# Will this change to a Trainium2 kernel pass its check?

The kernel runs 3 model parts in a row (vith, minicpm2, bitnet) on the 8 cores of one Trainium2 chip. It is written with Tile and Bass and kept as a source tree under src/, which a build step joins into one file. The check builds it, runs it in the instruction-level simulator with the race detector on, and compares the outputs with a reference. The source before the change passes.

## The change

~~~diff
--- a/src/bitnet/mlp.py
+++ b/src/bitnet/mlp.py
@@ -10,7 +10,7 @@
     ready = relayout.spread(k, sb["b_ht"][:], sb["b_hall"][:])
     yield
     ps = k.bank(GATE_BANK, SEQS, HIDDEN)
-    v = product.run(k, ps, sb["b_ht"], sb["b_wgate"], ready)
+    v = yield from product.run(k, ps, sb["b_ht"], sb["b_wgate"], ready)
     wait(nc.scalar, k.pe, v)
     v = k.act.mark(nc.scalar.activation(relu, ps, FN.Relu))
     wait(nc.scalar, k.act, v)
@@ -20,7 +20,7 @@
 def up(k):
     nc, sb = k.nc, k.sb
     ps = k.bank(UP_BANK, SEQS, HIDDEN)
-    v = product.run(k, ps, sb["b_ht"], sb["b_wup"])
+    v = yield from product.run(k, ps, sb["b_ht"], sb["b_wup"])
     wait(nc.vector, k.pe, v)
     v = k.dve.mark(nc.vector.tensor_tensor(sb["b_hid"][:], sb["b_relu"][:], ps, op=ALU.mult))
     turned = k.bank16(TURN_BANK, HID, HID_TILES * SEQS)
--- a/src/bitnet/oproj.py
+++ b/src/bitnet/oproj.py
@@ -9,7 +9,7 @@
     ready = relayout.spread(k, sb["b_ht"][:], sb["b_hall"][:])
     yield
     ps = k.bank(BANK, SEQS, OUT_COLS)
-    v = product.run(k, ps, sb["b_ht"], sb["b_wo"], ready)
+    v = yield from product.run(k, ps, sb["b_ht"], sb["b_wo"], ready)
     wait(nc.scalar, k.pe, v)
     v = k.act.mark(nc.scalar.copy(sb["b_y"][:], ps))
     wait(nc.vector, k.act, v)
--- a/src/bitnet/product.py
+++ b/src/bitnet/product.py
@@ -1,10 +1,12 @@
 from src.bitnet.config import TILES
 from src.common.section import wait
-def run(k, ps, x, w, ready=None):
+def run(k, ps, x, w, ready=None, every=5):
     pe = k.nc.tensor
     for t in range(TILES):
         if ready and t in ready:
             wait(pe, *ready[t])
         mm = pe.matmul(ps, lhsT=x[:, t, :], rhs=w[:, t, :], start=t == 0, stop=t == TILES - 1)
+        if t % every == every - 1 and t < TILES - 1:
+            yield
     return k.pe.mark(mm)
 
--- a/src/bitnet/qkv.py
+++ b/src/bitnet/qkv.py
@@ -8,7 +8,7 @@
     ready = relayout.spread(k, sb["b_ht"][:], sb["b_hall"][:])
     yield
     ps = k.bank(BANK, SEQS, QKV)
-    v = product.run(k, ps, sb["b_ht"], sb["b_wqkv"], ready)
+    v = yield from product.run(k, ps, sb["b_ht"], sb["b_wqkv"], ready)
     wait(nc.vector, k.pe, v)
     v = k.dve.mark(nc.vector.tensor_copy(sb["b_qkv"][:, 0:Q_COLS], ps[:, 0:Q_COLS]))
     wait(nc.scalar, k.dve, v)
--- a/src/bitnet/rope.py
+++ b/src/bitnet/rope.py
@@ -17,14 +17,12 @@
     v = k.pe.mark(nc.tensor.matmul(rot, lhsT=sb["b_rot"][:], rhs=sb["b_t"][:, 0:turned, :], start=True, stop=True))
     wait(nc.vector, k.pe, v)
     v = k.dve.mark(nc.vector.tensor_scalar(sb["b_q"][:].rearrange("p s n -> p (s n)"), rot[:, 0:COLS], SCALE, None, op0=ALU.mult))
-    wait(nc.scalar, k.dve, v)
-    v = k.act.mark(nc.scalar.copy(sb["b_k"][:].rearrange("p s n -> p (s n)"), rot[:, COLS:]))
-    wait(nc.vector, k.act, v)
+    v = k.dve.mark(nc.vector.tensor_copy(sb["b_k"][:].rearrange("p s n -> p (s n)"), rot[:, COLS:]))
+    wait(nc.vector, k.dve, v)
     k.dve.mark(nc.vector.tensor_tensor(columns(sb["b_prod"][:]), by_pair(sb["b_q"][:]), each_group(sb["b_k"][:]), op=ALU.mult))
     k.finish(
         pe=[TURN_BANK, ROT_BANK, "b_mine", "ident", "b_rot", "b_t"],
         dve=[TURN_BANK, ROT_BANK, "b_t", "b_q", "b_k", "b_prod"],
-        act=[ROT_BANK, "b_k"],
     )
     yield
 
--- a/src/bitnet/scores.py
+++ b/src/bitnet/scores.py
@@ -1,48 +1,72 @@
-from src.bitnet.config import COLS, HALF, PAST
+from src.bitnet.config import HALF, PAST
 from src.bitnet.views import by_pair, half, pairs
-from src.common.hw import FN, X, ALU
+from src.common.hw import ALU, FN, X
 from src.common.section import wait
-KEY_BANK, ROW_BANK, TURN_BANK = 2, 0, 1
+KEY_BANKS, ROW_BANKS, TURN_BANKS = (2, 4), (0, 5), (1, 6)
+class _Half:
+    def __init__(self, k, i):
+        self.k, self.i, self.cols = k, i, half(i)
+        self.st = k.bank(KEY_BANKS[i], 128, HALF)
+        self.rows = k.bank(ROW_BANKS[i], HALF, PAST + 1)
+        self.turned = k.bank16(TURN_BANKS[i], 128, HALF)
+        self.new = k.bank16(TURN_BANKS[i], 1, HALF, col0=512)
+        self.p = k.sb["b_p"][:, i, 0 : PAST + 1]
+        self.stat = k.sb["b_stat"][:, 3 * i : 3 * i + 3]
+    def score(self):
+        k, q = self.k, by_pair(self.k.sb["b_q"][:])
+        for pair, b, h, c in pairs()[self.i * 30 : self.i * 30 + 30]:
+            c -= self.i * HALF
+            mm = k.nc.tensor.matmul(self.st[:, c : c + 4], lhsT=k.sb["b_kt"][:, pair, :], rhs=q[:, b, h, :], start=True, stop=True)
+        self.scored = k.pe.mark(mm)
+    def keep(self):
+        wait(self.k.nc.vector, self.k.pe, self.scored)
+        self.kept = self.k.dve.mark(self.k.nc.vector.tensor_copy(self.k.sb["b_st"][:, self.cols], self.st))
+    def turn(self):
+        k, pe = self.k, self.k.nc.tensor
+        pe.matmul(self.rows[:, PAST : PAST + 1], lhsT=k.sb["b_prod"][:, self.cols], rhs=k.sb["one32"][:], start=True, stop=True)
+        wait(pe, k.dve, self.kept)
+        self.in_rows = k.pe.mark(pe.transpose(self.rows[:, 0:PAST], k.sb["b_st"][:, self.cols], k.sb["ident32"][:]))
+    def softmax(self):
+        k, dve, act, stat = self.k, self.k.nc.vector, self.k.nc.scalar, self.stat
+        wait(dve, k.pe, self.in_rows)
+        v = k.dve.mark(dve.reduce_max(stat[:, 0:1], self.rows, axis=X, negate=True))
+        wait(act, k.dve, v)
+        self.exped = k.act.mark(act.activation(self.p, self.rows, FN.Exp, bias=stat[:, 0:1], accum_out=stat[:, 1:2]))
+    def scale(self):
+        k, dve, stat = self.k, self.k.nc.vector, self.stat
+        wait(dve, k.act, self.exped)
+        wait(dve, k.dve, k.dve.mark(dve.reciprocal(stat[:, 2:3], stat[:, 1:2])))
+        self.scaled = k.dve.mark(dve.tensor_scalar(self.p, self.p, stat[:, 2:3], None, op0=ALU.mult))
+    def turn_back(self):
+        k, pe, ident = self.k, self.k.nc.tensor, self.k.sb["ident"][0:HALF, 0:HALF]
+        wait(pe, k.dve, self.scaled)
+        pe.transpose(self.turned, self.p[:, 0:PAST], ident)
+        v = k.pe.mark(pe.transpose(self.new, self.p[:, PAST : PAST + 1], ident))
+        wait(k.nc.scalar, k.pe, v)
+        v = k.act.mark(k.nc.scalar.copy(k.sb["b_pn"][:, self.cols], self.new))
+        wait(k.nc.vector, k.act, v)
+        k.dve.mark(k.nc.vector.tensor_copy(k.sb["b_pt"][:, self.cols], self.turned))
 def run(k):
-    nc, sb = k.nc, k.sb
-    pe, dve, act = nc.tensor, nc.vector, nc.scalar
-    st = k.bank(KEY_BANK, 128, COLS)
-    q = by_pair(sb["b_q"][:])
-    for pair, b, h, c in pairs():
-        mm = pe.matmul(st[:, c : c + 4], lhsT=sb["b_kt"][:, pair, :], rhs=q[:, b, h, :], start=True, stop=True)
-    wait(dve, k.pe, k.pe.mark(mm))
-    kept = [k.dve.mark(dve.tensor_copy(sb["b_st"][:, half(i)], st[:, half(i)])) for i in range(2)]
+    first, second = _Half(k, 0), _Half(k, 1)
+    first.score()
+    first.keep()
+    second.score()
+    second.keep()
+    first.turn()
+    first.softmax()
+    second.turn()
+    second.softmax()
     yield
-    rows = k.bank(ROW_BANK, HALF, 2 * (PAST + 1)).rearrange("p (i s) -> p i s", i=2)
-    for i in range(2):
-        pe.matmul(rows[:, i, PAST : PAST + 1], lhsT=sb["b_prod"][:, half(i)], rhs=sb["one32"][:], start=True, stop=True)
-        wait(pe, k.dve, kept[i])
-        tr = pe.transpose(rows[:, i, 0:PAST], sb["b_st"][:, half(i)], sb["ident32"][:])
-    v = k.pe.mark(tr)
-    p, stat = sb["b_p"][:, :, 0 : PAST + 1], sb["b_stat"]
-    wait(dve, k.pe, v)
-    v = k.dve.mark(dve.reduce_max(stat[:, 0:2], rows, axis=X, negate=True))
-    wait(act, k.dve, v)
-    exped = [k.act.mark(act.activation(p[:, i, :], rows[:, i, :], FN.Exp, bias=stat[:, i : i + 1], accum_out=stat[:, 2 + i : 3 + i])) for i in range(2)]
+    first.scale()
+    first.turn_back()
     yield
-    new, turned = k.bank16(TURN_BANK, 1, COLS, col0=512), k.bank16(TURN_BANK, 128, COLS)
-    for i in range(2):
-        wait(dve, k.act, exped[i])
-        wait(dve, k.dve, k.dve.mark(dve.reciprocal(stat[:, 4 + i : 5 + i], stat[:, 2 + i : 3 + i])))
-        v = k.dve.mark(dve.tensor_scalar(p[:, i, :], p[:, i, :], stat[:, 4 + i : 5 + i], None, op0=ALU.mult))
-        wait(pe, k.dve, v)
-        pe.transpose(turned[:, half(i)], p[:, i, 0:PAST], sb["ident"][0:HALF, 0:HALF])
-        tr = pe.transpose(new[:, half(i)], p[:, i, PAST : PAST + 1], sb["ident"][0:HALF, 0:HALF])
-    v = k.pe.mark(tr)
-    wait(act, k.pe, v)
-    v = k.act.mark(act.copy(sb["b_pn"][:], new))
-    wait(dve, k.act, v)
-    k.dve.mark(dve.tensor_copy(sb["b_pt"][:], turned))
-    banks = (KEY_BANK, ROW_BANK, TURN_BANK)
+    second.scale()
+    second.turn_back()
+    banks = (*KEY_BANKS, *ROW_BANKS, *TURN_BANKS)
     k.finish(
         pe=[*banks, "b_kt", "b_q", "b_prod", "one32", "b_st", "ident32", "ident", "b_p"],
         dve=[*banks, "b_st", "b_stat", "b_p", "b_pt"],
-        act=[ROW_BANK, TURN_BANK, "b_p", "b_stat", "b_pn"],
+        act=[*ROW_BANKS, *TURN_BANKS, "b_p", "b_stat", "b_pn"],
     )
     yield
 
--- a/src/minicpm2/attention.py
+++ b/src/minicpm2/attention.py
@@ -35,7 +35,7 @@
         mixes[len(units) - 1] = _mix(k, part, j)
     if 2 in heads:
         k.dve.mark(k.nc.vector.memset(sb[f"m_mix2{n}"][64:128, :], 0.0))
-    yield from attention.run(k, units, sb["m_p"], sb["m_stat"], mixes, by_act=lambda u: u % 3 != 2)
+    yield from attention.run(k, units, sb["m_p"], sb["m_stat"], mixes, by_act=lambda u: u % 2 == 0)
     banks, names = attention.banks(units), [f"m_pt{n}", "m_p", "m_stat"]
     k.finish(
         pe=[*banks, *names, *(["m_q01"] if set(heads) - {2} else []), *(["m_kq"] if set(heads) - {1} else []), *(["m_k2"] if set(heads) - {0} else []), "m_v", "ident", "causal"],
--- a/src/schedule.py
+++ b/src/schedule.py
@@ -106,8 +106,7 @@
     m_oproj.share(k, B)
     weave(k, "m_downc", m_mlp.down(k, C), (stream.beside(2), 0, 1))
     m_oproj.share(k, C)
-    weave(k, "b_gate", b_mlp.gate(k), (stream.beside(4), 0, 1))
-    weave(k, "m_norm2b", m_norms.second(k, B))
+    weave(k, "b_gate", b_mlp.gate(k), (m_norms.second(k, B), 1, 1), (stream.beside(4), 0, 1))
     m_norms.share(k, B)
     weave(k, "b_up", b_mlp.up(k), (stream.beside(4), 0, 1))
     b_mlp.share(k)
@@ -115,12 +114,11 @@
     m_output.to_dram(k, A)
     k.stage = "tail"
     weave(k, "m_gateb", m_mlp.gate_up(k, B, every=12), (m_output.finish(k, C), 1, 1))
-    weave(k, "m_rowsc", m_output.turn(k, C, (6, 7)))
+    weave(k, "m_downb", m_mlp.down(k, B), (m_output.turn(k, C, (6, 7)), 0, 1))
+    m_oproj.share(k, B)
     m_output.store(k, C)
     weave(k, "b_down", b_down.run(k))
     b_down.store(k)
-    weave(k, "m_downb", m_mlp.down(k, B))
-    m_oproj.share(k, B)
     m_output.to_dram(k, C)
     weave(k, "m_finb", m_output.finish(k, B))
     weave(k, "m_rowsb", m_output.turn(k, B, (6, 7)))
--- a/src/vith/attention.py
+++ b/src/vith/attention.py
@@ -20,7 +20,7 @@
         for j in range(HEADS)
         for i in range(2)
     ]
-    yield from attention.run(k, units, sb["v_p"], sb["v_stat"], {1: mix(0), 3: mix(1)}, by_act=lambda u: u != 1)
+    yield from attention.run(k, units, sb["v_p"], sb["v_stat"], {1: mix(0), 3: mix(1)}, by_act=lambda u: u % 2 == 0)
     banks, names = attention.banks(units), [f"v_pt{part.name}", "v_p", "v_stat"]
     k.finish(pe=[*banks, *names, "v_q", "v_k", "v_v", "ident"], act=[*banks, *names], dve=[*banks, *names, f"v_mix{part.name}"])
     yield
~~~

## Review

The diff turns product.run into a generator, splits scores.run into halves on six PSUM banks, and reorders weaves in schedule.py. Starting from the schedule.py hunks: which sections are woven together, and which share calls follow them?

~~~text
$ cat -n src/schedule.py | sed -n '60,135p'
60	    k.stage = "m_ab"
61	    weave(k, "m_qkva", warm(k, 3, 1, 8), (m_qkv.run(k, A), 0, 1), (m_norms.keep_input(k, A), 0, 1))
62	    weave(k, "m_attna", m_attention.run(k, A), (m_qkv.run(k, B), 0, 1), (stream.beside(5), 0, 1))
63	    weave(k, "m_oproja", m_oproj.run(k, A))
64	    m_oproj.share(k, A)
65	    weave(k, "m_firstc", _v1_to_m(k), (stream.beside(2), 0, 1), (m_norms.keep_input(k, B), 3, 1))
66	    m_norms.share(k, C)
67	    weave(k, "m_norm2a", m_norms.second(k, A), (m_norms.keep_input(k, C), 2, 1))
68	    m_norms.share(k, A)
69	    weave(k, "m_qkvc", m_qkv.run(k, C), (v_output.turn(k, V0, (6, 7)), 0, 1), (stream.beside(6), 0, 1))
70	    v_output.store(k, V0)
71	    weave(k, "m_gatea", m_mlp.gate_up(k, A, every=12, lag=1), (m_attention.run(k, C, (0,)), 0, 1))
72	    weave(k, "m_downa", m_mlp.down(k, A), (m_attention.run(k, C, (1,)), 0, 1))
73	    m_oproj.share(k, A)
74	    weave(k, "m_attnc2", m_attention.run(k, C, (2,)), (v_output.turn(k, V1, (0, 1)), 0, 1))
75	    v_output.store(k, V1)
76	    k.stage = "m_c"
77	    weave(k, "b_first", _a_to_bitnet(k))
78	    b_norms.share(k)
79	    weave(k, "m_oprojc", m_oproj.run(k, C))
80	    m_oproj.share(k, C)
81	    weave(k, "m_attnb0", m_attention.run(k, B, (0, 1)), (m_output.turn(k, A, (0, 1)), 3, 1))
82	def _a_to_bitnet(k):
83	    yield from m_output.finish(k, A)
84	    yield from b_norms.first(k, k.dve.count)
85	def _bitnet(k, stream):
86	    k.stage = "b_attn"
87	    weave(k, "b_qkv", b_qkv.run(k))
88	    b_qkv.share(k)
89	    weave(k, "m_norm2c", m_norms.second(k, C), (b_norms.keep_input(k), 1, 1))
90	    m_norms.share(k, C)
91	    b_norms.slices(k)
92	    m_output.store(k, A)
93	    weave(k, "m_attnb2", m_attention.run(k, B, (2,)), (stream.beside(5), 0, 1))
94	    weave(k, "b_rope", b_rope.run(k), (warm(k, 3, 3, 2), 0, 1))
95	    weave(k, "b_scores", b_scores.run(k), (warm(k, 3, 3, 2), 0, 1))
96	    weave(k, "b_mix", b_mix.run(k))
97	    b_mix.share(k)
98	    k.stage = "b_oproj"
99	    weave(k, "m_gatec0", m_mlp.gate_up(k, C, 0, 2, every=12), (stream.beside(4), 0, 1))
100	    weave(k, "b_oproj", b_oproj.run(k))
101	    b_oproj.share(k)
102	    weave(k, "m_gatec1", m_mlp.gate_up(k, C, 2, 4, every=12), (stream.beside(4), 0, 1))
103	    k.stage = "b_mlp"
104	    weave(k, "b_norm2", b_norms.second(k), (m_oproj.run(k, B), 0, 1))
105	    b_norms.share(k)
106	    m_oproj.share(k, B)
107	    weave(k, "m_downc", m_mlp.down(k, C), (stream.beside(2), 0, 1))
108	    m_oproj.share(k, C)
109	    weave(k, "b_gate", b_mlp.gate(k), (stream.beside(4), 0, 1))
110	    weave(k, "m_norm2b", m_norms.second(k, B))
111	    m_norms.share(k, B)
112	    weave(k, "b_up", b_mlp.up(k), (stream.beside(4), 0, 1))
113	    b_mlp.share(k)
114	    v_output.to_dram(k)
115	    m_output.to_dram(k, A)
116	    k.stage = "tail"
117	    weave(k, "m_gateb", m_mlp.gate_up(k, B, every=12), (m_output.finish(k, C), 1, 1))
118	    weave(k, "m_rowsc", m_output.turn(k, C, (6, 7)))
119	    m_output.store(k, C)
120	    weave(k, "b_down", b_down.run(k))
121	    b_down.store(k)
122	    weave(k, "m_downb", m_mlp.down(k, B))
123	    m_oproj.share(k, B)
124	    m_output.to_dram(k, C)
125	    weave(k, "m_finb", m_output.finish(k, B))
126	    weave(k, "m_rowsb", m_output.turn(k, B, (6, 7)))
127	    m_output.store_last(k, B)
128	def run(k, stream):
129	    k.stage = "start"
130	    _start(k, stream)
131	    _vith(k, stream)
132	    _minicpm2(k, stream)
133	    _bitnet(k, stream)
~~~

The lines show the weave lists and order but not the meaning of the numbers: b_gate is to be woven with m_norms.second for B, m_downb with m_output.turn for C on (6, 7), and b_scores with warm at 3. Which PSUM bank constants does each section declare, and where are weave and finish defined?

~~~text
$ grep -rnE 'BANKS?\b.*=|BANK, .*=|product\.run|def (weave|warm|second|finish|bank|bank16|run|turn|banks|beside|share|mark|wait)\b' src
src/minicpm2/output.py:5:def finish(k, part):
src/minicpm2/output.py:7:    yield from residual.add(k, k.sb[f"m_x{n}"][:], k.sb[f"m_rs{n}"][:], norm.BANK, scale=DAMP, copy16=k.sb[f"m_y{n}"][:], keep=False)
src/minicpm2/output.py:8:def turn(k, part, banks):
src/minicpm2/tables.py:17:def turn(k):
src/minicpm2/mlp.py:6:BANKS = (0, 1)
src/minicpm2/mlp.py:35:    k.finish(pe=[*BANKS, "m_wgate", "m_wup", f"m_hall{n}"], act=[*BANKS, "m_gate"], dve=[*BANKS, "m_gate", f"m_hid{n}"])
src/minicpm2/attention.py:27:def run(k, part, heads=range(HEADS)):
src/minicpm2/qkv.py:37:def run(k, part):
src/minicpm2/norms.py:8:def share(k, part):
src/minicpm2/norms.py:20:def second(k, part):
src/minicpm2/norms.py:23:    x_at, _ = yield from residual.add(k, x, sb[f"m_rs{n}"][:], norm.BANK, scale=DAMP)
src/minicpm2/oproj.py:3:BANKS = (0, 1)
src/minicpm2/oproj.py:4:def run(k, part):
src/minicpm2/oproj.py:12:def share(k, part):
src/schedule.py:128:def run(k, stream):
src/common/norm.py:3:BANK, STAT_BANK = 2, 7
src/common/norm.py:40:    k.finish(pe=[STAT_BANK, "ones", *k.named(x16)], dve=[STAT_BANK, f"nm_xg_{tag}", *k.named(x, gain)], act=[f"nm_sq_{tag}", f"nm_xg_{tag}"])
src/common/norm.py:66:    row, ps = k.sb[f"nm_row_{tag}"][:, 0:n], k.bank(STAT_BANK, 128, n, col0=256)
src/common/norm.py:78:    k.finish(pe=[STAT_BANK, "ones", f"nm_sq_{tag}"], act=[STAT_BANK, "eps", f"nm_row_{tag}"], dve=[f"nm_row_{tag}", f"nm_xg_{tag}", *k.named(out, *([bias] if bias is not None else []))])
src/common/section.py:6:    def mark(self, inst):
src/common/section.py:10:def wait(engine, line, count):
src/common/section.py:33:def weave(k, name, main, *others):
src/common/stream.py:39:    def beside(self, count):
src/common/rows.py:2:def turn(k, out, y, banks):
src/common/vectors.py:29:def turn(k, bank):
src/common/attention.py:3:S_BANKS, T_BANKS = (3, 4, 5), (6, 7)
src/common/attention.py:5:def banks(units):
src/common/attention.py:10:def run(k, units, p_ring, stat, mixes, by_act):
src/common/attention.py:31:    def turn(u):
src/common/attention.py:46:        src = k.bank16(T_BANKS[u % 2], 128, len(unit.starts) * unit.rows).rearrange("p (c n) -> p c n", n=unit.rows)
src/common/matmul.py:25:def warm(k, bank, steps, count):
src/common/kernel.py:9:    def bank(self, i, rows, cols, row0=0, col0=0):
src/common/kernel.py:11:    def bank16(self, i, rows, cols, row0=0, col0=0):
src/common/kernel.py:14:    def finish(self, **used):
src/vith/output.py:6:def finish(k, part):
src/vith/output.py:8:    yield from residual.add(k, k.sb[f"v_x{n}"][:], k.sb[f"v_rs{n}"][:], norm.BANK, copy16=k.sb[f"v_y{n}"][:], keep=False)
src/vith/output.py:9:def turn(k, part, banks):
src/vith/mlp.py:7:BANKS = (0, 1)
src/vith/mlp.py:8:def up(k, part, lo=0, hi=HID_TILES, banks=BANKS, lag=0):
src/vith/attention.py:5:def run(k, part):
(82 lines in all)
~~~

Printed: norm.BANK is 2, STAT_BANK 7, attention S_BANKS (3, 4, 5) and T_BANKS (6, 7), minicpm2 mlp BANKS (0, 1); the list was cut at 40 of 82, so bitnet banks and product.run callers remain unseen. src/common/section.py defines mark, wait and weave: how do they order engines, and what does a weave do at its end?

~~~text
$ cat -n src/common/section.py | sed -n '1,60p'
1	from contextlib import contextmanager
2	SETS = 3
3	class Line:
4	    def __init__(self, tc, name):
5	        self.sem, self.count = tc.alloc_semaphore(name), 0
6	    def mark(self, inst):
7	        inst.then_inc(self.sem, 1)
8	        self.count += 1
9	        return self.count
10	def wait(engine, line, count):
11	    if count:
12	        engine.wait_ge(line.sem, count)
13	class Lines:
14	    def __init__(self, tc):
15	        self.sets = [{n: Line(tc, f"{n}{i}") for n in ("pe", "act", "dve", "pool")} for i in range(SETS)]
16	        self.turn = 0
17	    def next(self):
18	        self.turn += 1
19	        lines = self.sets[self.turn % SETS]
20	        for line in lines.values():
21	            line.count = 0
22	        return lines
23	@contextmanager
24	def section(k, name):
25	    lines = k.lines.next()
26	    k.pe, k.act, k.dve, k.pool = (lines[n] for n in ("pe", "act", "dve", "pool"))
27	    k.done = {}
28	    with k.tc.tile_critical(name=name, done=k.done):
29	        yield
30	        for line in lines.values():
31	            if line.count:
32	                k.done.setdefault((line.sem, line.count), [])
33	def weave(k, name, main, *others):
34	    with section(k, name):
35	        for i, _ in enumerate(main):
36	            for stage, first, every in others:
37	                if i >= first and (i - first) % every == 0:
38	                    next(stage, None)
39	        for stage, _, _ in others:
40	            for _ in stage:
41	                pass
~~~

The printed list also names src/common/attention.py as the code behind the by_act hunks in minicpm2 and vith: which engine does by_act select, which waits guard the p ring, the stat tile and the T_BANKS, and do those waits depend on the u % 3 or u % 2 pattern?

~~~text
$ cat -n src/common/attention.py | sed -n '1,75p'
1	from src.common.hw import ALU, FN, X
2	from src.common.section import wait
3	S_BANKS, T_BANKS = (3, 4, 5), (6, 7)
4	RING = 3
5	def banks(units):
6	    return (*S_BANKS[: len(units)], *T_BANKS[: len(units)])
7	class Unit:
8	    def __init__(self, rows, keys, score, starts, store):
9	        self.rows, self.keys, self.score, self.starts, self.store = rows, keys, score, starts, store
10	def run(k, units, p_ring, stat, mixes, by_act):
11	    pe, dve, act = k.nc.tensor, k.nc.vector, k.nc.scalar
12	    n = len(units)
13	    scored, peaked, exped, normed, turned, stored = ({} for _ in range(6))
14	    free = {}
15	    ident = k.sb["ident"]
16	    def score(u):
17	        unit = units[u]
18	        if u - 3 in exped:
19	            wait(pe, k.act, exped[u - 3])
20	        scored[u] = k.pe.mark(unit.score(k.bank(S_BANKS[u % 3], unit.rows, unit.keys)))
21	    def peak(u):
22	        unit, st = units[u], stat[0 : units[u].rows, u, :]
23	        ps = k.bank(S_BANKS[u % 3], unit.rows, unit.keys)
24	        wait(dve, k.pe, scored[u])
25	        peaked[u] = k.dve.mark(dve.reduce_max(st[:, 0:1], ps, axis=X, negate=True))
26	        wait(act, k.dve, peaked[u])
27	        if u - RING in turned:
28	            wait(act, k.pe, turned[u - RING])
29	        p = p_ring[0 : unit.rows, u % RING, 0 : unit.keys]
30	        exped[u] = k.act.mark(act.activation(p, ps, FN.Exp, bias=st[:, 0:1], accum_out=st[:, 1:2]))
31	    def turn(u):
32	        unit, st = units[u], stat[0 : units[u].rows, u, :]
33	        p = p_ring[0 : unit.rows, u % RING, :]
34	        wait(dve, k.act, exped[u])
35	        wait(dve, k.dve, k.dve.mark(dve.reciprocal(st[:, 2:3], st[:, 1:2])))
36	        normed[u] = k.dve.mark(dve.tensor_scalar(p[:, 0 : unit.keys], p[:, 0 : unit.keys], st[:, 2:3], None, op0=ALU.mult))
37	        if u % 2 in free:
38	            wait(pe, *free[u % 2])
39	        wait(pe, k.dve, normed[u])
40	        ps = k.bank16(T_BANKS[u % 2], 128, len(unit.starts) * unit.rows)
41	        for c, at in enumerate(unit.starts):
42	            tr = pe.transpose(ps[:, c * unit.rows : (c + 1) * unit.rows], p[:, at : at + 128], ident[0 : unit.rows, 0 : unit.rows])
43	        turned[u] = k.pe.mark(tr)
44	    def store(u):
45	        unit = units[u]
46	        src = k.bank16(T_BANKS[u % 2], 128, len(unit.starts) * unit.rows).rearrange("p (c n) -> p c n", n=unit.rows)
47	        line, engine, copy = (k.act, act, act.copy) if by_act(u) else (k.dve, dve, dve.tensor_copy)
48	        wait(engine, k.pe, turned[u])
49	        stored[u] = free[u % 2] = (line, line.mark(copy(unit.store, src)))
50	    def mix(u):
51	        for v in range(max(0, u - 1), u + 1):
52	            wait(pe, *stored[v])
53	        free[u % 2] = mixes[u](T_BANKS[u % 2])
54	    score(0)
55	    for step in range(n + 2):
56	        if step + 1 < n:
57	            score(step + 1)
58	        if step < n:
59	            peak(step)
60	        yield
61	        if 0 <= step - 1 < n:
62	            turn(step - 1)
63	        if 0 <= step - 2 < n:
64	            store(step - 2)
65	            if step - 2 in mixes:
66	                mix(step - 2)
~~~

Attention: mix(u) itself waits on the last two stores (lines 51-52), and before it turn(u) has PE wait on free[u % 2] (lines 37-38), the mark of store u-2 or of the mix after it; alternating act and dve also puts the store of u behind that of u-2 on one engine. Section counts are shared by woven generators. Next, m_norms.second runs beside b_gate: do the norm helpers in src/common/norm.py wait on their own marks, or on counts that b_gate may move?

~~~text
$ cat -n src/common/norm.py | sed -n '1,80p'
1	from src.common.hw import ALU, BF16, CORES, F32, FN
2	from src.common.section import wait
3	BANK, STAT_BANK = 2, 7
4	WIDE = 12 * 32
5	_LIVES = (("v0", "start", "v_mlp"), ("v1", "start", "v_mlp"), ("ma", "v_mlp", "m_ab"), ("mb", "v_mlp", "b_mlp"), ("mc", "m_ab", "b_attn"), ("b", "m_c", "end"))
6	ENTRIES = [
7	    (f"nm_{kind}_{name}", (128, size), dtype, first, last)
8	    for name, first, last in _LIVES
9	    for kind, size, dtype in (("sq", WIDE, BF16), ("xg", WIDE, F32), ("row", 64, F32))
10	]
11	def spread(ap, tiles):
12	    return ap.unsqueeze(1).broadcast_to([ap.shape[0], tiles, ap.shape[1]])
13	def along(ap, n):
14	    return ap.unsqueeze(2).broadcast_to([ap.shape[0], ap.shape[1], n])
15	def flat(buffer, tiles, n):
16	    return buffer[:, 0 : tiles * n].rearrange("p (t n) -> p t n", n=n)
17	def column_sums(k, ps, src, tiles):
18	    for i, t in enumerate(tiles):
19	        mm = k.nc.tensor.matmul(ps, lhsT=k.sb["ones"][:], rhs=src[:, t, :], start=i == 0, stop=i == len(tiles) - 1)
20	    return k.pe.mark(mm)
21	def rstd(k, row, ps, width, after):
22	    act = k.nc.scalar
23	    wait(act, k.pe, after)
24	    v = k.act.mark(act.activation(row, ps, FN.Ln, bias=k.sb["eps"][:], scale=1.0 / width))
25	    wait(act, k.act, v)
26	    return k.act.mark(act.activation(row, row, FN.Exp, scale=-0.5))
27	def center(k, tag, x, x16, gain, x_at=0, x16_at=0):
28	    nc, tiles, n = k.nc, x.shape[1], x.shape[2]
29	    sq, xg = (flat(k.sb[f"nm_{kind}_{tag}"], tiles, n) for kind in ("sq", "xg"))
30	    mean = k.bank(STAT_BANK, 128, n)
31	    wait(nc.tensor, k.dve, x16_at)
32	    v = column_sums(k, mean, x16, range(tiles))
33	    wait(nc.vector, k.dve, x_at)
34	    wait(nc.vector, k.pe, v)
35	    v = k.dve.mark(nc.vector.scalar_tensor_tensor(xg, spread(mean, tiles), -1.0 / (128 * tiles), x, op0=ALU.mult, op1=ALU.add))
36	    wait(nc.scalar, k.dve, v)
37	    v = k.act.mark(nc.scalar.activation(sq, xg, FN.Square))
38	    wait(nc.vector, k.act, v)
39	    k.dve.mark(nc.vector.tensor_tensor(xg, xg, along(gain, n), op=ALU.mult))
40	    k.finish(pe=[STAT_BANK, "ones", *k.named(x16)], dve=[STAT_BANK, f"nm_xg_{tag}", *k.named(x, gain)], act=[f"nm_sq_{tag}", f"nm_xg_{tag}"])
41	    yield
42	    return v
43	def runs(tiles_of):
44	    out, first = [], 0
45	    for i in range(1, len(tiles_of) + 1):
46	        if i == len(tiles_of) or tiles_of[i] != tiles_of[i - 1] + 1:
47	            out.append((first, i, tiles_of[first]))
48	            first = i
49	    return out
50	def squares(k, tag, x, gain, tiles_of, x_at=0):
51	    nc, n = k.nc, x.shape[2]
52	    sq = flat(k.sb[f"nm_sq_{tag}"], x.shape[1], n)
53	    xg = flat(k.sb[f"nm_xg_{tag}"], len(tiles_of), n)
54	    wait(nc.scalar, k.dve, x_at)
55	    wait(nc.vector, k.dve, x_at)
56	    squared = k.act.mark(nc.scalar.activation(sq, x, FN.Square))
57	    for first, last, at in runs(tiles_of):
58	        v = k.dve.mark(nc.vector.tensor_tensor(xg[:, first:last, :], x[:, at : at + last - first, :], along(gain[:, first:last], n), op=ALU.mult))
59	    k.finish(act=[f"nm_sq_{tag}", *k.named(x)], dve=[f"nm_xg_{tag}", *k.named(x, gain)])
60	    yield
61	    return squared
62	def scale(k, tag, out, tiles_of, squared, bias=None):
63	    nc, n, tiles = k.nc, out.shape[2], out.shape[1]
64	    have = max(tiles_of) + 1
65	    sq, xg = flat(k.sb[f"nm_sq_{tag}"], have, n), flat(k.sb[f"nm_xg_{tag}"], tiles, n)
66	    row, ps = k.sb[f"nm_row_{tag}"][:, 0:n], k.bank(STAT_BANK, 128, n, col0=256)
67	    wait(nc.tensor, k.act, squared)
68	    v = column_sums(k, ps, sq, tiles_of)
69	    v = rstd(k, row, ps, 128 * len(tiles_of), v)
70	    wait(nc.vector, k.act, v)
71	    wait(nc.vector, k.dve, k.dve.count)
72	    if bias is None:
73	        k.dve.mark(nc.vector.tensor_tensor(out, xg, spread(row, tiles), op=ALU.mult))
74	    else:
75	        v = k.dve.mark(nc.vector.tensor_tensor(xg, xg, spread(row, tiles), op=ALU.mult))
76	        wait(nc.vector, k.dve, v)
77	        k.dve.mark(nc.vector.tensor_tensor(out, xg, along(bias, n), op=ALU.add))
78	    k.finish(pe=[STAT_BANK, "ones", f"nm_sq_{tag}"], act=[STAT_BANK, "eps", f"nm_row_{tag}"], dve=[f"nm_row_{tag}", f"nm_xg_{tag}", *k.named(out, *([bias] if bias is not None else []))])
79	    yield
~~~

norm.py: waits use returned marks or values handed in by the caller (x_at, x16_at, squared), except line 71, which waits on the section's dve count of marks already issued; second uses banks 2 and 7. Now for bitnet: do its bank constants avoid 2 and 7 in gate, and who calls product.run?

~~~text
$ grep -rnE 'BANK.* = |product\.|def (pairs|half|by_pair)|return|TILES = |HALF|PAST =|COLS = |for .* in .*range|k\.act|k\.pool|k\.finish|b_hall' src/bitnet
src/bitnet/down.py:5:BANK = 7
src/bitnet/down.py:11:    for t in range(steps):
src/bitnet/down.py:15:    k.finish(pe=[BANK, "b_hidall", "b_wdown"], dve=[BANK, "b_x1s", "b_out"])
src/bitnet/mix.py:6:MIX_BANK, NEW_BANK = 7, 5
src/bitnet/mix.py:21:    k.finish(pe=[MIX_BANK, NEW_BANK, "b_v", "b_pt", "b_pn", "ones"], dve=[MIX_BANK, NEW_BANK, "b_mnew", "b_t", "b_mix"])
src/bitnet/mix.py:24:    exchange.gather(k, k.sb["b_hall"][:], k.sb["b_mix"][:].rearrange("p t n -> p (t n)"))
src/bitnet/product.py:5:    for t in range(TILES):
src/bitnet/product.py:9:    return k.pe.mark(mm)
src/bitnet/config.py:3:TILES = WIDTH // 128
src/bitnet/config.py:11:PAST = 128
src/bitnet/config.py:13:COLS = PAIRS * GROUPS
src/bitnet/config.py:14:HALF = COLS // 2
src/bitnet/config.py:15:Q_COLS = 320
src/bitnet/config.py:16:KV_COLS = 80
src/bitnet/config.py:18:OUT_COLS = 320
src/bitnet/config.py:20:HID_TILES = 4
src/bitnet/tables.py:14:    k.finish(dve=["b_sgn", "b_trig", "b_rot", "swap", "ident"])
src/bitnet/mlp.py:6:GATE_BANK, UP_BANK, TURN_BANK = 4, 5, 6
src/bitnet/mlp.py:10:    ready = relayout.spread(k, sb["b_ht"][:], sb["b_hall"][:])
src/bitnet/mlp.py:13:    v = product.run(k, ps, sb["b_ht"], sb["b_wgate"], ready)
src/bitnet/mlp.py:15:    v = k.act.mark(nc.scalar.activation(relu, ps, FN.Relu))
src/bitnet/mlp.py:16:    wait(nc.scalar, k.act, v)
src/bitnet/mlp.py:17:    k.act.mark(nc.scalar.activation(relu, relu, FN.Square))
src/bitnet/mlp.py:18:    k.finish(pe=[GATE_BANK, "b_ht", "b_wgate"], dve=["b_ht", "b_hall"], act=[GATE_BANK, "b_ht", "b_hall", "b_relu"])
src/bitnet/mlp.py:23:    v = product.run(k, ps, sb["b_ht"], sb["b_wup"])
src/bitnet/mlp.py:29:    for m in range(HID_TILES):
src/bitnet/mlp.py:33:    k.finish(pe=[UP_BANK, TURN_BANK, "b_ht", "b_wup", "b_hid", "ident"], dve=[UP_BANK, TURN_BANK, "b_relu", "b_hid", "b_hidt"])
src/bitnet/rope.py:5:TURN_BANK, ROT_BANK = 0, 1
src/bitnet/rope.py:10:    for s in range(slots):
src/bitnet/rope.py:21:    v = k.act.mark(nc.scalar.copy(sb["b_k"][:].rearrange("p s n -> p (s n)"), rot[:, COLS:]))
src/bitnet/rope.py:22:    wait(nc.vector, k.act, v)
src/bitnet/rope.py:24:    k.finish(
src/bitnet/plan.py:1:from src.bitnet.config import COLS, DIM, HALF, HEADS, HID, HIDDEN, HID_TILES, KV, KV_COLS, MINE, OUT_COLS, PAIRS, PAST, Q_COLS, QKV, SEQS, TILES, WIDTH
src/bitnet/plan.py:23:    ("b_hall", (128, CORES, TILES * MINE), BF16, "m_ab", "tail"),
src/bitnet/plan.py:35:    ("b_p", (HALF, 2, PAST + 2), BF16, "b_attn", "b_attn"),
src/bitnet/plan.py:36:    ("b_stat", (HALF, 8), F32, "b_attn", "b_attn"),
src/bitnet/plan.py:50:    return lambda k: k.ins[name][:, :].rearrange("(t p) m -> p t m", p=p)
src/bitnet/plan.py:52:    return lambda t: t[:, :, lo:hi]
src/bitnet/plan.py:54:    return lambda k: k.ins[name][:, :, :, :].rearrange("b h s e -> s (b h) e")
src/bitnet/cache.py:5:        engine, copy, line = (nc.scalar, nc.scalar.copy, k.act) if by_act else (nc.vector, nc.vector.tensor_copy, k.dve)
(86 lines in all)
~~~

bitnet mlp uses banks 4, 5, 6 and norm uses 2 and 7, so b_gate and m_norm2b are disjoint on those lines; b_stat has 8 columns. Callers of product.run beyond mlp.py and the pairs layout were not in the 40 printed. For the tail: which buffers and banks do minicpm2 down, turn, share and store use?

~~~text
$ grep -rnE 'def (down|share|store|to_dram|turn|finish|second|store_last)|k\.finish|exchange\.|rows\.|BANKS\[|matmul\.|residual|norm\.|mixes|Unit\(|m_part|m_out|k\.stage' src/minicpm2
src/minicpm2/output.py:1:from src.common import exchange, norm, residual, rows
src/minicpm2/output.py:5:def finish(k, part):
src/minicpm2/output.py:7:    yield from residual.add(k, k.sb[f"m_x{n}"][:], k.sb[f"m_rs{n}"][:], norm.BANK, scale=DAMP, copy16=k.sb[f"m_y{n}"][:], keep=False)
src/minicpm2/output.py:8:def turn(k, part, banks):
src/minicpm2/output.py:9:    yield from rows.turn(k, _rows(k, part), k.sb[f"m_y{part.name}"][:], banks)
src/minicpm2/output.py:10:def store(k, part):
src/minicpm2/output.py:11:    exchange.rows_everywhere(k, k.dram["m_out"][:, :], _rows(k, part), (part,))
src/minicpm2/output.py:12:def to_dram(k, *parts):
src/minicpm2/output.py:14:    k.nc.sync.dma_start(k.outs[1][rows, :], k.dram["m_out"][rows, :], cond=k.is_rank0)
src/minicpm2/output.py:15:def store_last(k, part):
src/minicpm2/output.py:16:    exchange.gather(k, k.sb["m_rowsall"][:], _rows(k, part))
src/minicpm2/tables.py:17:def turn(k):
src/minicpm2/tables.py:30:    k.finish(pe=[0, 1, "m_trig", "ident"], dve=["m_trig", "m_p"], act=[0, 1, "m_cos", "m_sin"])
src/minicpm2/mlp.py:35:    k.finish(pe=[*BANKS, "m_wgate", "m_wup", f"m_hall{n}"], act=[*BANKS, "m_gate"], dve=[*BANKS, "m_gate", f"m_hid{n}"])
src/minicpm2/mlp.py:39:    k.finish(dve=["m_wdown", "m_wo2"])
src/minicpm2/mlp.py:41:def down(k, part, every=None):
src/minicpm2/mlp.py:44:        k, part, sb[f"m_part{n}"][:], range(TILES),
src/minicpm2/plan.py:53:        (f"m_part{_n}", (128, CORES, TILES * _w), BF16, _oproj, _out),
src/minicpm2/attention.py:29:    units, mixes = [], {}
src/minicpm2/attention.py:34:            units.append(attention.Unit(rows, at + rows, _score(k, j, at, rows), TILE_STARTS[0 : i + 1], store))
src/minicpm2/attention.py:35:        mixes[len(units) - 1] = _mix(k, part, j)
src/minicpm2/attention.py:38:    yield from attention.run(k, units, sb["m_p"], sb["m_stat"], mixes, by_act=lambda u: u % 3 != 2)
src/minicpm2/attention.py:40:    k.finish(
src/minicpm2/qkv.py:62:    k.finish(
src/minicpm2/norms.py:1:from src.common import exchange, norm, residual
src/minicpm2/norms.py:8:def share(k, part):
src/minicpm2/norms.py:9:    exchange.gather(k, k.sb[f"m_hall{part.name}"][:], k.sb[f"m_h{part.name}"][:].rearrange("p t n -> p (t n)"))
src/minicpm2/norms.py:12:    squared = yield from norm.squares(k, tag, _input(k, part), k.sb["vec"][:, column("minicpm2_g_a")], TILE_OF, x_at)
src/minicpm2/norms.py:13:    yield from norm.scale(k, tag, k.sb[f"m_h{part.name}"][:], TILE_OF, squared)
src/minicpm2/norms.py:18:    k.finish(act=k.named(x[:], y))
src/minicpm2/norms.py:20:def second(k, part):
src/minicpm2/norms.py:23:    x_at, _ = yield from residual.add(k, x, sb[f"m_rs{n}"][:], norm.BANK, scale=DAMP)
src/minicpm2/norms.py:24:    squared = yield from norm.squares(k, tag, x, sb["vec"][:, column("minicpm2_g_m")], range(12), x_at)
src/minicpm2/norms.py:25:    yield from norm.scale(k, tag, sb[f"m_h{n}"][:], range(12), squared)
src/minicpm2/oproj.py:8:        k, part, sb[f"m_part{n}"][:], range(TILES),
src/minicpm2/oproj.py:12:def share(k, part):
src/minicpm2/oproj.py:13:    exchange.swap(k, k.sb[f"m_rs{part.name}"][:], k.sb[f"m_part{part.name}"][:])
~~~

Shown: m_part, m_rs and m_h are named per part, turn takes its banks as an argument, and mixes are keyed by the last unit of a head. From attention.py: store(u+1) waits on turned[u+1], which is queued before mix(u). Which engine ends mix in minicpm2, and is m_pt indexed per head, so that no store overwrites what a mix still reads?

~~~text
$ cat -n src/minicpm2/attention.py | sed -n '1,46p'
1	from src.common import attention
2	from src.common.section import wait
3	from src.minicpm2.config import DIM, HEADS, PART_TILES, TILE_SIZES, TILE_STARTS
4	def _operands(sb, j):
5	    if j == 0:
6	        return sb["m_q01"][0:64, :], sb["m_kq"][0:64, :]
7	    return (sb["m_q01"] if j == 1 else sb["m_kq"])[64:128, :], sb["m_k2"][64:128, :]
8	def _score(k, j, at, rows):
9	    sb, pe, end = k.sb, k.nc.tensor, at + rows
10	    q, key = _operands(sb, j)
11	    def go(ps):
12	        pe.matmul(ps, lhsT=q[:, at:end], rhs=key[:, 0:end], start=True, stop=False)
13	        return pe.matmul(ps[:, at:end], lhsT=sb["ident"][0:rows, 0:rows], rhs=sb["causal"][0:rows, 0:rows], start=False, stop=True)
14	    return go
15	def _mix(k, part, j):
16	    sb, nc, n = k.sb, k.nc, part.name
17	    row = 64 if j == 1 else 0
18	    def go(bank):
19	        ps = k.bank(bank, DIM, part.count, row0=row)
20	        last = PART_TILES[n][-1]
21	        for c in range(last + 1):
22	            rows, lo = TILE_SIZES[c], max(0, TILE_STARTS[c] - part.first)
23	            mm = nc.tensor.matmul(ps[:, lo:], lhsT=sb["m_v"][0:rows, c, :], rhs=sb[f"m_pt{n}"][0:rows, j, c, lo:], start=c == 0, stop=c == last)
24	        wait(nc.vector, k.pe, k.pe.mark(mm))
25	        return k.dve, k.dve.mark(nc.vector.tensor_copy(sb[f"m_mix{2 if j == 2 else '01'}{n}"][row : row + DIM, :], ps))
26	    return go
27	def run(k, part, heads=range(HEADS)):
28	    sb, n = k.sb, part.name
29	    units, mixes = [], {}
30	    for j in heads:
31	        for i in PART_TILES[n]:
32	            at, rows = TILE_STARTS[i], TILE_SIZES[i]
33	            store = sb[f"m_pt{n}"][:, j, 0 : i + 1, at - part.first : at - part.first + rows]
34	            units.append(attention.Unit(rows, at + rows, _score(k, j, at, rows), TILE_STARTS[0 : i + 1], store))
35	        mixes[len(units) - 1] = _mix(k, part, j)
36	    if 2 in heads:
37	        k.dve.mark(k.nc.vector.memset(sb[f"m_mix2{n}"][64:128, :], 0.0))
38	    yield from attention.run(k, units, sb["m_p"], sb["m_stat"], mixes, by_act=lambda u: u % 3 != 2)
39	    banks, names = attention.banks(units), [f"m_pt{n}", "m_p", "m_stat"]
40	    k.finish(
41	        pe=[*banks, *names, *(["m_q01"] if set(heads) - {2} else []), *(["m_kq"] if set(heads) - {1} else []), *(["m_k2"] if set(heads) - {0} else []), "m_v", "ident", "causal"],
42	        act=[*banks, *names],
43	        dve=[*banks, *names, *[f"m_mix{m}{n}" for m in ("01", "2") if set(heads) & ({0, 1} if m == "01" else {2})]],
44	    )
45	    yield
~~~

In vith, the diff hunk moves unit 3 from act to dve with mixes after units 1 and 3: how does v_pt place its units, which engine drains each mix in src/vith/attention.py, and does store on units 2 or 3 still follow the reads of mix(0)?

~~~text
$ cat -n src/vith/attention.py | sed -n '1,45p'
1	from src.common import attention
2	from src.common.hw import TOKENS
3	from src.common.section import wait
4	from src.vith.config import DIM, HEADS
5	def run(k, part):
6	    nc, sb = k.nc, k.sb
7	    pt, mix_out = sb[f"v_pt{part.name}"], sb[f"v_mix{part.name}"]
8	    def score(j, at):
9	        return lambda ps: nc.tensor.matmul(ps, lhsT=sb["v_q"][:, j, at : at + 128], rhs=sb["v_k"][:, j, :], start=True, stop=True)
10	    def mix(j):
11	        def go(bank):
12	            ps = k.bank(bank, DIM, part.count)
13	            for c in range(4):
14	                mm = nc.tensor.matmul(ps, lhsT=sb["v_v"][:, c, j * DIM : (j + 1) * DIM], rhs=pt[:, j, c, :], start=c == 0, stop=c == 3)
15	            wait(nc.vector, k.pe, k.pe.mark(mm))
16	            return k.dve, k.dve.mark(nc.vector.tensor_copy(mix_out[:, j, :], ps))
17	        return go
18	    units = [
19	        attention.Unit(128, TOKENS, score(j, part.first + i * 128), range(0, TOKENS, 128), pt[:, j, :, i * 128 : (i + 1) * 128])
20	        for j in range(HEADS)
21	        for i in range(2)
22	    ]
23	    yield from attention.run(k, units, sb["v_p"], sb["v_stat"], {1: mix(0), 3: mix(1)}, by_act=lambda u: u != 1)
24	    banks, names = attention.banks(units), [f"v_pt{part.name}", "v_p", "v_stat"]
25	    k.finish(pe=[*banks, *names, "v_q", "v_k", "v_v", "ident"], act=[*banks, *names], dve=[*banks, *names, f"v_mix{part.name}"])
26	    yield
~~~

Both pt tiles are indexed by head j and mixes drain on dve, so stores never overwrite another head's reads there, and alternating engines covers store u-2 through store u. Next the scores hunk slices pairs() by 30: does pairs yield 60, and what are COLS and HALF?

~~~text
$ grep -rnE '^(from|PAIRS|MINE|HEADS|GROUPS|KV|SEQS|WIDTH|HIDDEN|QKV|HALF|COLS) ?= |def (pairs|half|by_pair|each_group|columns)|for (b|h|pair|i, |s)\b.* in |slice\(|append\(|c = |return .*(rearrange|unsqueeze|GROUPS|HALF|MINE|PAIRS)|product\.run|def spread|(sb|k)\[?.?"?b_(k|pn|pt|p|st|stat|prod|kt|q)"\]' src/bitnet
src/bitnet/mix.py:11:    v = k.pe.mark(pe.matmul(pn, lhsT=sb["ones"][0:1, :], rhs=sb["b_pn"][:], start=True, stop=True))
src/bitnet/mix.py:17:    for pair, b, h, c in pairs():
src/bitnet/mix.py:18:        mm = pe.matmul(out[:, c : c + 4], lhsT=sb["b_v"][:, pair, :], rhs=sb["b_pt"][:, c : c + 4], start=True, stop=True)
src/bitnet/config.py:2:WIDTH = 2560
src/bitnet/config.py:5:SEQS = 96
src/bitnet/config.py:6:MINE = 12
src/bitnet/config.py:7:KV = 5
src/bitnet/config.py:8:GROUPS = 4
src/bitnet/config.py:9:HEADS = KV * GROUPS
src/bitnet/config.py:12:PAIRS = MINE * KV
src/bitnet/config.py:13:COLS = PAIRS * GROUPS
src/bitnet/config.py:14:HALF = COLS // 2
src/bitnet/config.py:17:QKV = Q_COLS + 2 * KV_COLS
src/bitnet/config.py:21:HIDDEN = HID * HID_TILES
src/bitnet/mlp.py:13:    v = product.run(k, ps, sb["b_ht"], sb["b_wgate"], ready)
src/bitnet/mlp.py:23:    v = product.run(k, ps, sb["b_ht"], sb["b_wup"])
src/bitnet/rope.py:10:    for s in range(slots):
src/bitnet/rope.py:19:    v = k.dve.mark(nc.vector.tensor_scalar(sb["b_q"][:].rearrange("p s n -> p (s n)"), rot[:, 0:COLS], SCALE, None, op0=ALU.mult))
src/bitnet/rope.py:21:    v = k.act.mark(nc.scalar.copy(sb["b_k"][:].rearrange("p s n -> p (s n)"), rot[:, COLS:]))
src/bitnet/rope.py:23:    k.dve.mark(nc.vector.tensor_tensor(columns(sb["b_prod"][:]), by_pair(sb["b_q"][:]), each_group(sb["b_k"][:]), op=ALU.mult))
src/bitnet/plan.py:50:    return lambda k: k.ins[name][:, :].rearrange("(t p) m -> p t m", p=p)
src/bitnet/plan.py:54:    return lambda k: k.ins[name][:, :, :, :].rearrange("b h s e -> s (b h) e")
src/bitnet/cache.py:12:        free[bank] = line, line.mark(copy(k.sb["b_kt"][:, lo:hi, :].rearrange("p c s -> p (c s)"), ps))
src/bitnet/scores.py:10:    q = by_pair(sb["b_q"][:])
src/bitnet/scores.py:11:    for pair, b, h, c in pairs():
src/bitnet/scores.py:12:        mm = pe.matmul(st[:, c : c + 4], lhsT=sb["b_kt"][:, pair, :], rhs=q[:, b, h, :], start=True, stop=True)
src/bitnet/scores.py:14:    kept = [k.dve.mark(dve.tensor_copy(sb["b_st"][:, half(i)], st[:, half(i)])) for i in range(2)]
src/bitnet/scores.py:18:        pe.matmul(rows[:, i, PAST : PAST + 1], lhsT=sb["b_prod"][:, half(i)], rhs=sb["one32"][:], start=True, stop=True)
src/bitnet/scores.py:20:        tr = pe.transpose(rows[:, i, 0:PAST], sb["b_st"][:, half(i)], sb["ident32"][:])
src/bitnet/scores.py:22:    p, stat = sb["b_p"][:, :, 0 : PAST + 1], sb["b_stat"]
src/bitnet/scores.py:38:    v = k.act.mark(act.copy(sb["b_pn"][:], new))
src/bitnet/scores.py:40:    k.dve.mark(dve.tensor_copy(sb["b_pt"][:], turned))
src/bitnet/views.py:2:def by_pair(ap):
src/bitnet/views.py:3:    return ap.rearrange("p (h g) b -> p b h g", g=GROUPS)
src/bitnet/views.py:4:def each_group(ap):
src/bitnet/views.py:5:    return ap.rearrange("p h b -> p b h").unsqueeze(3).broadcast_to([128, MINE, KV, GROUPS])
src/bitnet/views.py:6:def columns(ap):
src/bitnet/views.py:7:    return ap.rearrange("p (b h g) -> p b h g", h=KV, g=GROUPS)
src/bitnet/views.py:8:def half(i):
src/bitnet/views.py:9:    return slice(i * HALF, (i + 1) * HALF)
(46 lines in all)
~~~

Beside the pairs layout, the tail hunk moves m_oproj.share for B, which is exchange.swap, ahead of m_output.store for C, which is exchange.rows_everywhere, and ahead of b_down.store. In src/common/exchange.py: which semaphores do these use, and can their new order collide?

~~~text
$ cat -n src/common/exchange.py | sed -n '1,70p'
1	from contextlib import contextmanager
2	from src.common.hw import CORES, GROUP
3	SEMS = 48
4	@contextmanager
5	def opened(k, receivers):
6	    outs = [(k.sb[r] if isinstance(r, str) else r)[:] for r in receivers]
7	    with k.tc.collective(replica_groups=GROUP, shared_outs=outs, sems=SEMS) as k.cc:
8	        k.slots = iter(k.cc.sems)
9	        yield
10	def _move(k, out, calls, how):
11	    got = next(k.slots)
12	    n = sum(k.cc.remote_dma_broadcast_einops(dst, src, remote_sem=got, **{how: pattern}) for dst, src, pattern in calls)
13	    k.cc.wait_inc(got, n, acquire=[out])
14	def gather(k, out, mine):
15	    _move(k, out, [(out, mine, "R p f -> S p R f")], "repeat")
16	def swap(k, out, parts):
17	    _move(k, out, [(out, parts, "R p S f -> S p R f")], "rearrange")
18	def rows_everywhere(k, out, rows, parts):
19	    calls, at = [], 0
20	    for part in parts:
21	        calls.append((out[part.cols, :], rows[at : at + part.width, :], "R p f -> S (R p) f"))
22	        at += part.width
23	    _move(k, out, calls, "repeat")
24	def sequences_to_owner(k, mine, qkv, q_cols):
25	    q_end = CORES * q_cols
26	    q = mine[:, 0:q_end].rearrange("a (r f) -> a r f", r=CORES)
27	    kv = mine[:, q_end:].rearrange("a (c r f) -> a c r f", c=2, r=CORES)
28	    _move(k, mine, [
29	        (q, qkv[:, 0:q_cols], "R (S a) f -> S a R f"),
30	        (kv, qkv[:, q_cols:].rearrange("n (c f) -> n c f", c=2), "R (S a) c f -> S a c R f"),
31	    ], "rearrange")
32	def rows_to_owner(k, mine, cols):
33	    _move(k, mine, [(mine.rearrange("a (r f) -> a r f", r=CORES), cols, "R (S a) f -> S a R f")], "rearrange")
34	def columns_to_owner(k, mine, rows):
35	    _move(k, mine, [(mine, rows, "R a (S f) -> S (R a) f")], "rearrange")
~~~

Exchange takes a fresh semaphore slot for each move, so swap and rows_everywhere share none; the views list was cut before pairs, and MINE 12 times KV 5 gives 60 pairs, with COLS 240 and HALF 120. Last: in what order does pairs run, which banks does down take, and where are raw counts used?

~~~text
$ grep -rnE '\.(dve|act|pe|pool)\.count\b|def pairs|range\((PAIRS|MINE|KV)\)|\* KV\b|, BANKS\b|bank=BANK|banks=BANKS|banks\[|self\.done|copy16|k\.bank\(bank\b' src
src/minicpm2/output.py:7:    yield from residual.add(k, k.sb[f"m_x{n}"][:], k.sb[f"m_rs{n}"][:], norm.BANK, scale=DAMP, copy16=k.sb[f"m_y{n}"][:], keep=False)
src/minicpm2/mlp.py:34:    yield from pipeline(k, groups, BANKS, take, every, lag)
src/minicpm2/mlp.py:46:        HID_TILES, BANKS, ["m_wdown", f"m_hid{n}"], every,
src/minicpm2/attention.py:19:        ps = k.bank(bank, DIM, part.count, row0=row)
src/minicpm2/qkv.py:7:    ps = k.bank(bank, rows, part.count)
src/minicpm2/qkv.py:20:    ps = k.bank(bank, 128, n)
src/minicpm2/oproj.py:10:        2, BANKS, ["m_wo01", "m_wo2", f"m_mix01{n}", f"m_mix2{n}"],
src/schedule.py:55:        yield from m_norms.first(k, part, k.dve.count)
src/schedule.py:58:    yield from m_norms.first(k, C, k.dve.count)
src/schedule.py:84:    yield from b_norms.first(k, k.dve.count)
src/common/norm.py:71:    wait(nc.vector, k.dve, k.dve.count)
src/common/stream.py:42:            if k.pe.count:
src/common/stream.py:43:                k.nc.sync.wait_ge(k.pe.sem, k.pe.count)
src/common/matmul.py:7:        free[banks[g % len(banks)]] = take(g, ps, count)
src/common/matmul.py:9:        bank = banks[g % len(banks)]
src/common/matmul.py:12:        ps = k.bank(bank, rows, cols * len(products))
src/common/matmul.py:28:            mm = k.nc.tensor.matmul(k.bank(bank, 128, 512), lhsT=k.sb["ident"][:], rhs=k.sb["filler"][:], start=True, stop=True)
src/common/residual.py:3:def add(k, x, rs, bank, scale=1.0, copy16=None, keep=True):
src/common/residual.py:7:    ps = k.bank(bank, 128, size)
src/common/residual.py:13:    for out in ([copy16] if copy16 is not None else []) + ([x] if keep else []):
src/common/residual.py:16:    k.finish(pe=[bank, "ident", *k.named(rs)], dve=[bank, *k.named(x, *([copy16] if copy16 is not None else []))])
src/common/kernel.py:10:        return self.banks[i][row0 : row0 + rows, col0 : col0 + cols]
src/common/kernel.py:12:        view = self.banks[i][row0 : row0 + rows, :].bitcast(BF16)
src/common/kernel.py:18:            listed = self.done.setdefault((line.sem, line.count), [])
src/common/kernel.py:19:            listed.extend((self.banks[t] if isinstance(t, int) else self.sb[t])[:] for t in things)
src/vith/output.py:8:    yield from residual.add(k, k.sb[f"v_x{n}"][:], k.sb[f"v_rs{n}"][:], norm.BANK, copy16=k.sb[f"v_y{n}"][:], keep=False)
src/vith/mlp.py:8:def up(k, part, lo=0, hi=HID_TILES, banks=BANKS, lag=0):
src/vith/mlp.py:27:        HID_TILES, BANKS, ["v_wdown", f"v_hid{n}"], every,
src/vith/attention.py:12:            ps = k.bank(bank, DIM, part.count)
src/vith/norms.py:20:    x_at, x16_at = yield from residual.add(k, x, sb[f"v_rs{n}"][:], norm.BANK, copy16=x16)
src/vith/oproj.py:9:        HEADS, BANKS, ["v_wo", f"v_mix{n}"],
src/bitnet/config.py:12:PAIRS = MINE * KV
src/bitnet/views.py:10:def pairs():
src/bitnet/views.py:11:    return [(b * KV + h, b, h, (b * KV + h) * GROUPS) for b in range(MINE) for h in range(KV)]
~~~

The last lines closed the main hazard: pairs runs b then h with c equal to pair times GROUPS. Down uses BANKS, finish lists tiles per semaphore and count, and stream.py 42-43 waits on the issued pe count. The bodies of rows.turn and residual.add, and tile_critical's clears, were not read and stay open. Does the changed kernel pass the check?

## Verdict

1. Change: scores splits into halves on six banks, product.run yields, by_act alternates, rope's copy moves to dve, and two tail or mlp sections merge.
2. Scores: views.py 11 gives 60 pairs (MINE 12 times KV 5) with c = pair * 4, so pairs 0-29 fill columns 0-119, which is half 0. The halves use banks 2, 0, 1 and 4, 5, 6; warm holds 3. Statistics use columns 0-5 of 8. The marks in the diff guard each bank, and finish lists each.
3. Attention: the mix waits on stores u-1 and u (lines 51-52). Alternating engines put store u behind store u-2 on one engine, and pt is indexed by head j. The free mark carries its own line.
4. Gate with norm2: gate has bank 4, norm has 2 and 7. Waits use issued marks; norm.py 71 and stream.py 42-43 use counts already issued, so no cycle is visible.
5. Rope: one dve mark follows both writes, and the product waits on it.
6. Tail: down has banks (0, 1), turn has (6, 7); exchange moves take separate slots (exchange.py 11). The m_rs overwrite by share(B) likely follows every core's norm2 read, since gate_up needs m_hall from all cores.
7. Open: rows.turn, residual.add and semaphore clearing were not read. The heaviest risk, half-to-pair mapping, comes out correct, so the kernel likely passes.

Forecast: passes.

## The check

~~~text
tile_stack_vith_minicpm2_bitnet.py: 50 modules, 1676 lines
Relative error of output 0 in the simulator: 3.357e-03
Relative error of output 1 in the simulator: 3.805e-03
Relative error of output 2 in the simulator: 6.495e-03
1 passed
~~~

## What the pass rests on

The kernel passed and the printed errors do not show why. In the scores hunk second.turn queues PE writes to its row bank while first.softmax may still read rows, so the separate ROW_BANKS entries look decisive. How does tile_critical treat the done lists: would a duplicate or an unused tensor listed there be refused?

~~~text
$ grep -rnE 'def tile_critical|done\b.*(for|=|in |:|raise|assert)|never|not accessed|duplicate|untouched' lib/concourse/tile.py
(library or docs, not printed)
~~~

On the kernel's own side, printed lines 18-19 of src/common/kernel.py extend a done list per semaphore and count. Does finish deduplicate the things it is given?

~~~text
$ cat -n src/common/kernel.py | sed -n '1,40p'
1	from src.common.hw import BF16
2	from src.common.section import Lines
3	class Kernel:
4	    def __init__(self, tc, ins, outs, arena):
5	        self.tc, self.nc, self.ins, self.outs = tc, tc.nc, ins, outs
6	        self.sb, self.banks = arena, arena.banks
7	        self.lines = Lines(tc)
8	        self.dram = {}
9	    def bank(self, i, rows, cols, row0=0, col0=0):
10	        return self.banks[i][row0 : row0 + rows, col0 : col0 + cols]
11	    def bank16(self, i, rows, cols, row0=0, col0=0):
12	        view = self.banks[i][row0 : row0 + rows, :].bitcast(BF16)
13	        return view[:, col0 : col0 + cols]
14	    def finish(self, **used):
15	        for name, things in used.items():
16	            line = getattr(self, name)
17	            assert line.count, name
18	            listed = self.done.setdefault((line.sem, line.count), [])
19	            listed.extend((self.banks[t] if isinstance(t, int) else self.sb[t])[:] for t in things)
20	    def named(self, *aps):
21	        return [self.sb.name_of[ap.tensor.name] for ap in aps]
~~~

For a break of the row bank choice the changed source itself decides what orders the two halves. In the changed src/bitnet/scores.py, which waits stand on PE before second.turn writes its rows, and which dve and act reads of the first rows are still ahead at that point?

~~~text
$ cat -n src/bitnet/scores.py | sed -n '1,73p'
1	from src.bitnet.config import HALF, PAST
2	from src.bitnet.views import by_pair, half, pairs
3	from src.common.hw import ALU, FN, X
4	from src.common.section import wait
5	KEY_BANKS, ROW_BANKS, TURN_BANKS = (2, 4), (0, 5), (1, 6)
6	class _Half:
7	    def __init__(self, k, i):
8	        self.k, self.i, self.cols = k, i, half(i)
9	        self.st = k.bank(KEY_BANKS[i], 128, HALF)
10	        self.rows = k.bank(ROW_BANKS[i], HALF, PAST + 1)
11	        self.turned = k.bank16(TURN_BANKS[i], 128, HALF)
12	        self.new = k.bank16(TURN_BANKS[i], 1, HALF, col0=512)
13	        self.p = k.sb["b_p"][:, i, 0 : PAST + 1]
14	        self.stat = k.sb["b_stat"][:, 3 * i : 3 * i + 3]
15	    def score(self):
16	        k, q = self.k, by_pair(self.k.sb["b_q"][:])
17	        for pair, b, h, c in pairs()[self.i * 30 : self.i * 30 + 30]:
18	            c -= self.i * HALF
19	            mm = k.nc.tensor.matmul(self.st[:, c : c + 4], lhsT=k.sb["b_kt"][:, pair, :], rhs=q[:, b, h, :], start=True, stop=True)
20	        self.scored = k.pe.mark(mm)
21	    def keep(self):
22	        wait(self.k.nc.vector, self.k.pe, self.scored)
23	        self.kept = self.k.dve.mark(self.k.nc.vector.tensor_copy(self.k.sb["b_st"][:, self.cols], self.st))
24	    def turn(self):
25	        k, pe = self.k, self.k.nc.tensor
26	        pe.matmul(self.rows[:, PAST : PAST + 1], lhsT=k.sb["b_prod"][:, self.cols], rhs=k.sb["one32"][:], start=True, stop=True)
27	        wait(pe, k.dve, self.kept)
28	        self.in_rows = k.pe.mark(pe.transpose(self.rows[:, 0:PAST], k.sb["b_st"][:, self.cols], k.sb["ident32"][:]))
29	    def softmax(self):
30	        k, dve, act, stat = self.k, self.k.nc.vector, self.k.nc.scalar, self.stat
31	        wait(dve, k.pe, self.in_rows)
32	        v = k.dve.mark(dve.reduce_max(stat[:, 0:1], self.rows, axis=X, negate=True))
33	        wait(act, k.dve, v)
34	        self.exped = k.act.mark(act.activation(self.p, self.rows, FN.Exp, bias=stat[:, 0:1], accum_out=stat[:, 1:2]))
35	    def scale(self):
36	        k, dve, stat = self.k, self.k.nc.vector, self.stat
37	        wait(dve, k.act, self.exped)
38	        wait(dve, k.dve, k.dve.mark(dve.reciprocal(stat[:, 2:3], stat[:, 1:2])))
39	        self.scaled = k.dve.mark(dve.tensor_scalar(self.p, self.p, stat[:, 2:3], None, op0=ALU.mult))
40	    def turn_back(self):
41	        k, pe, ident = self.k, self.k.nc.tensor, self.k.sb["ident"][0:HALF, 0:HALF]
42	        wait(pe, k.dve, self.scaled)
43	        pe.transpose(self.turned, self.p[:, 0:PAST], ident)
44	        v = k.pe.mark(pe.transpose(self.new, self.p[:, PAST : PAST + 1], ident))
45	        wait(k.nc.scalar, k.pe, v)
46	        v = k.act.mark(k.nc.scalar.copy(k.sb["b_pn"][:, self.cols], self.new))
47	        wait(k.nc.vector, k.act, v)
48	        k.dve.mark(k.nc.vector.tensor_copy(k.sb["b_pt"][:, self.cols], self.turned))
49	def run(k):
50	    first, second = _Half(k, 0), _Half(k, 1)
51	    first.score()
52	    first.keep()
53	    second.score()
54	    second.keep()
55	    first.turn()
56	    first.softmax()
57	    second.turn()
58	    second.softmax()
59	    yield
60	    first.scale()
61	    first.turn_back()
62	    yield
63	    second.scale()
64	    second.turn_back()
65	    banks = (*KEY_BANKS, *ROW_BANKS, *TURN_BANKS)
66	    k.finish(
67	        pe=[*banks, "b_kt", "b_q", "b_prod", "one32", "b_st", "ident32", "ident", "b_p"],
68	        dve=[*banks, "b_st", "b_stat", "b_p", "b_pt"],
69	        act=[*ROW_BANKS, *TURN_BANKS, "b_p", "b_stat", "b_pn"],
70	    )
71	    yield
~~~

The source shows that second.turn waits on PE for kept of the second half only, while first.softmax reads its rows later. finish removes no duplicates. The grep in lib/concourse/tile.py showed no line on done lists. How is done handled in lib/concourse: would repeated or untouched tensors in it be refused?

~~~text
$ grep -rnE '\bdone\b' lib/concourse
(library or docs, not printed)
~~~

The grep pointed to lib/concourse/tile_rust.pyi line 854, where tile_critical takes done as a map from semaphore and count to tensor lists. What does the stub there say of those lists: is a tensor named twice, or named without an access in the block, refused?

~~~text
$ cat -n lib/concourse/tile_rust.pyi | sed -n '850,925p'
(library or docs, not printed)
~~~

The stub at tile_rust.pyi line 854 gives only the signature of tile_critical, so it did not show how repeated or unused tensors in done are treated. The patch therefore lists bank 0 once and drops bank 5. With both row halves on bank 0, does the check report an unordered PE write against the dve or act reads?

The second half's own row bank guards the first half's rows. On PE, second.turn waits (line 27) for its own kept mark alone, and dve marks that before first.softmax begins (lines 52-56). With both halves on bank 0, its matmul and transpose (lines 26, 28) follow first.turn directly and overwrite rows 0-119, columns 0-128, while reduce_max on dve (line 32) and Exp on act (line 34) still read them. No wait orders these, so a data race should be reported.

~~~diff
--- a/src/bitnet/scores.py
+++ b/src/bitnet/scores.py
@@ -7,7 +7,7 @@
     def __init__(self, k, i):
         self.k, self.i, self.cols = k, i, half(i)
         self.st = k.bank(KEY_BANKS[i], 128, HALF)
-        self.rows = k.bank(ROW_BANKS[i], HALF, PAST + 1)
+        self.rows = k.bank(ROW_BANKS[0], HALF, PAST + 1)
         self.turned = k.bank16(TURN_BANKS[i], 128, HALF)
         self.new = k.bank16(TURN_BANKS[i], 1, HALF, col0=512)
         self.p = k.sb["b_p"][:, i, 0 : PAST + 1]
@@ -62,11 +62,11 @@
     yield
     second.scale()
     second.turn_back()
-    banks = (*KEY_BANKS, *ROW_BANKS, *TURN_BANKS)
+    banks = (*KEY_BANKS, ROW_BANKS[0], *TURN_BANKS)
     k.finish(
         pe=[*banks, "b_kt", "b_q", "b_prod", "one32", "b_st", "ident32", "ident", "b_p"],
         dve=[*banks, "b_st", "b_stat", "b_p", "b_pt"],
-        act=[*ROW_BANKS, *TURN_BANKS, "b_p", "b_stat", "b_pn"],
+        act=[ROW_BANKS[0], *TURN_BANKS, "b_p", "b_stat", "b_pn"],
     )
     yield
 
~~~

The build should succeed, and a worker should raise PsumBankConflict on PSUM bank 0, likely between the PE transpose of second.turn and the first half's reduce_max on DVE.

~~~text
tile_stack_vith_minicpm2_bitnet.py: 50 modules, 1676 lines
E   concourse.bass_interp.WorkerRaceCondition: Worker process crashed during simulation: 1 (exit code 1), 2 (exit code 1), 3 (exit code 1), 4 (exit code 1), 5 (exit code 1), 7 (exit code 1), 8 (exit code 1)
E   Worker 1 raised bass_rust.PsumBankConflict: PSUM bank conflict (core 0): DVE READ(bank0) and the earlier PE WRITE(bank0) both use PSUM bank 0, partitions 0-31, and nothing orders them: the earlier instruction is PE instruction #1350 and engine DVE is only synchronized with PE instructions through #1348. Two engines may not access one 2048-byte PSUM bank within the same 32-partition quadrant at the same time, reads included and whether or not their bytes overlap (here partitions 0-119 on PE and 0-119 on DVE): the bank is one single-ported RAM per partition and the hardware does not arbitrate. On trn2 the NEFF runs to completion and NRT reports TRAINIUM_NC_ERROR_TYPE_PSUM_COLLISION (NRT_EXEC_COMPLETED_WITH_ERR, code 1004), a colliding read can return corrupted data and a colliding Activation or DVE write is mostly dropped; measured for every pairing of a PE write, an Activation read or write and a DVE read or write in one block, clean across quadrants and across banks. Order the two with a semaphore wait, or put them on different banks. (neuron-cc's scheduler fences such pairs, in 
E   Prior Instruction I-2999 :  PE Matmult wait:S[dve2]>=58 out=[dt.float32@bank0_set:[[512, 120], [1, 128]]] in=[dt.float32@timed_kernel/ident32_95_set:[[128, 128], [1, 128]], dt.float32@timed_kernel/b_st_238_set+120:[[240, 128], [1, 120]]] start_tensor_calc=True stop_tensor_calc=True is_transpose=True tile_size=(128, 128) tile_position=(0, 0)  update:S[pe2]++1 layer=timed_kernel
E   Current Instruction I-2994 : DVE TensorReduce wait:S[DMAHOSTGEN0_88]>=96 out=[dt.float32@timed_kernel/b_stat_240_set:[[8, 120], [1, 1]]] in=[dt.float32@bank0_set:[[512, 120], [1, 129]]] op=AluOpType.max axis=AxisListType.X negate=True  update:S[dve2]++1 layer=timed_kernel
E   Prior WRITE AP: PhysicalAccessPattern(ap=[[512, 120], [1, 128]], offset=0, dtype=dt.float32, dynamic_ap_info=None, memref='bank0', memsetref='bank0_set', shape_register=None, bass_ap=None)
E   Current READ AP: PhysicalAccessPattern(ap=[[512, 120], [1, 129]], offset=0, dtype=dt.float32, dynamic_ap_info=None, memref='bank0', memsetref='bank0_set', shape_register=None, bass_ap=None)
E   Prior Instruction Traceback:
E     File "test_sim_stack_vith_minicpm2_bitnet.py", line 1161, in test_tile_stack_vith_minicpm2_bitnet
E       _rtest()
E     File "test_sim_stack_vith_minicpm2_bitnet.py", line 867, in test_tile_stack_vith_minicpm2_bitnet
E       _ret = tile_stack_vith_minicpm2_bitnet_kernel(tc, ins, outs)
E     File "src/main.py:20, in tile_stack_vith_minicpm2_bitnet_kernel
E       schedule__run(k, common_stream__Stream(k, vith_plan__LOADS + bitnet_plan__KEYS + minicpm2_plan__LOADS + bitnet_plan__LOADS, schedule__STAGES))
E     File "src/schedule.py:131, in schedule__run
E       schedule___bitnet(k, stream)
E     File "src/schedule.py:95, in schedule___bitnet
E       common_section__weave(k, "b_scores", bitnet_scores__run(k), (common_matmul__warm(k, 3, 3, 2), 0, 1))
E     File "src/common/section.py:35, in common_section__weave
E       for i, _ in enumerate(main):
E     File "src/bitnet/scores.py:57, in bitnet_scores__run
E       second.turn()
E     File "src/bitnet/scores.py:28, in turn
E       self.in_rows = k.pe.mark(pe.transpose(self.rows[:, 0:bitnet_config__PAST], k.sb["b_st"][:, self.cols], k.sb["ident32"][:]))
E   Current Instruction Traceback:
E     File "test_sim_stack_vith_minicpm2_bitnet.py", line 1161, in test_tile_stack_vith_minicpm2_bitnet
E       _rtest()
E     File "test_sim_stack_vith_minicpm2_bitnet.py", line 867, in test_tile_stack_vith_minicpm2_bitnet
E       _ret = tile_stack_vith_minicpm2_bitnet_kernel(tc, ins, outs)
E     File "src/main.py:20, in tile_stack_vith_minicpm2_bitnet_kernel
E       schedule__run(k, common_stream__Stream(k, vith_plan__LOADS + bitnet_plan__KEYS + minicpm2_plan__LOADS + bitnet_plan__LOADS, schedule__STAGES))
E     File "src/schedule.py:131, in schedule__run
E       schedule___bitnet(k, stream)
E     File "src/schedule.py:95, in schedule___bitnet
E       common_section__weave(k, "b_scores", bitnet_scores__run(k), (common_matmul__warm(k, 3, 3, 2), 0, 1))
E     File "src/common/section.py:35, in common_section__weave
E       for i, _ in enumerate(main):
E     File "src/bitnet/scores.py:56, in bitnet_scores__run
E       first.softmax()
E     File "src/bitnet/scores.py:32, in softmax
E       v = k.dve.mark(dve.reduce_max(stat[:, 0:1], self.rows, axis=common_hw__X, negate=True))
E   (The other workers' errors are in this exception's `raised`, and on stderr.)
1 failed
~~~

## Why

In src/bitnet/scores.py, second.turn makes PE wait at line 27 for the second half's kept mark; dve makes that mark before first.softmax's reduce_max, so no wait there places second.turn's writes after the first half's reads. With ROW_BANKS (0, 5) these writes go to bank 5, and the check passed. With both halves on bank 0, and bank 5 dropped from the finish lists, worker 1 raised PsumBankConflict: nothing orders the PE transpose of line 28 and the DVE reduce_max of line 32. The runs do not isolate the other hunks.

In this kernel, two row halves in one bank held before the change, where dve's read waited for the last PE transpose into it; without such a wait for the first half's read, halves in separate banks held and halves in one bank failed.

Read before the verdict: src/schedule.py:60-135, src/common/section.py:1-60, src/common/attention.py:1-75, src/common/norm.py:1-80, src/minicpm2/attention.py:1-46, src/vith/attention.py:1-45, src/common/exchange.py:1-70.
